# Will this change to a Trainium2 kernel pass its check?

The kernel runs 4 model parts in a row (lintf, samvit, mingru, tinystar) on the 8 cores of one Trainium2 chip. It is written with Tile and Bass and kept as a source tree under src/, which a build step joins into one file. The check builds it, runs it in the instruction-level simulator with the race detector on, and compares the outputs with a reference. The source before the change passes.

## The change

~~~diff
--- a/src/schedule.py
+++ b/src/schedule.py
@@ -58,7 +58,7 @@
             warm.spin(p, 0, 10)
             rows = exchange.swap(p, "rows", t("l.pair")[:, 0, :], t("l.pair")[:, 1, :], y)
             p.stream.through("s.far", after=rows.here)
-        with p.section("samvit"):
+        with p.section("samvit_mingru_tinystar"):
             s_attend.ahead(p)
             s_attend.prepare(p)
             qk, v = s_attend.stage(p, side)
@@ -71,9 +71,8 @@
             exchange.to_first(p, "y0", [(p.gathered["y0"], t("l.pair")[:, 1, :])], None)
             halves = exchange.scatter(p, "halves", t("s.halves"), t("s.part"), part, "R (m S j) c -> S (R m j) c", m=4, j=4)
             p.stream.through("m.gate", after=halves.here)
-        with p.section("mingru_tinystar"):
             p.act.engine.preload_act_table(FN.Silu)
-            piece, y1 = m_windows.stage(p, None)
+            piece, y1 = m_windows.stage(p, halves.there)
             pieces = exchange.gather(p, "pieces", t("m.pieces"), t("m.piece").rearrange("p k r -> p (k r)"), piece)
             p.stream.through("m.wo", after=pieces.here)
             ready = ahead(p)
~~~

## Review

The diff merges section "mingru_tinystar" into "samvit" and passes halves.there instead of None to m_windows.stage. What do the sections enclose in src/schedule.py around both hunks?

~~~text
$ cat -n src/schedule.py | sed -n '1,80p'
1	from contextlib import ExitStack
2	from src.common import consts, exchange, outputs, slots, warm
3	from src.common.isa import ALU, FN
4	from src.common.program import Program
5	from src.lintf import attend as l_attend
6	from src.lintf import loads as l_loads
7	from src.lintf import mix as l_mix
8	from src.lintf import mlp as l_mlp
9	from src.lintf import plan as l_plan
10	from src.mingru import loads as m_loads
11	from src.mingru import mlp as m_mlp
12	from src.mingru import plan as m_plan
13	from src.mingru import scan as m_scan
14	from src.mingru import windows as m_windows
15	from src.samvit import attend as s_attend
16	from src.samvit import loads as s_loads
17	from src.samvit import mlp as s_mlp
18	from src.samvit import plan as s_plan
19	from src.samvit import scores as s_scores
20	from src.tinystar import attend as t_attend
21	from src.tinystar import keys as t_keys
22	from src.tinystar import loads as t_loads
23	from src.tinystar import mlp as t_mlp
24	from src.tinystar import plan as t_plan
25	from src.tinystar import query as t_query
26	from src.tinystar import total as t_total
27	PLAN = [*consts.PLAN, *slots.PLAN, *l_plan.PLAN, *s_plan.PLAN, *m_plan.PLAN, *t_plan.PLAN]
28	def fill(p, core):
29	    first, second = s_loads.batches(p, core)
30	    m_own, m_late = m_loads.batches(p)
31	    vec, kn, vn, t_first, t_late = t_loads.batches(p, core)
32	    small, gates, wo = m_own[:1], m_own[1:4], m_own[4:]
33	    gate, up, down = m_late
34	    for batches in (first, second, gates, [kn], small, [vec], [gate, up], wo, [down], t_first, [vn], t_late):
35	        p.stream.add(batches)
36	def ahead(p):
37	    ready = m_scan.ahead(p)
38	    t_query.ahead(p)
39	    p.dve.tensor_scalar(p.t("t.eighth"), p.t("t.rows")[0:2, :], 0.125, None, ALU.mult)
40	    return ready
41	def run(tc, ins, outs):
42	    with ExitStack() as stack, tc.manual_schedule():
43	        p = Program(tc, ins, outs, PLAN, stack)
44	        t, nc = p.t, p.nc
45	        p.stream.add(l_loads.batches(p))
46	        side = nc.vector.snap(nc.vector.partition_id() // 4)
47	        p.gathered = slots.gathered(p)
48	        with p.section("lintf"):
49	            p.stream.through("l.rows2")
50	            core = nc.sync.partition_id()
51	            fill(p, core)
52	            consts.make(p)
53	            nc.gpsimd.remote_dma_hostgen_rebase()
54	            k, mine = l_attend.stage(p)
55	            states = exchange.gather(p, "states", t("l.states"), t("l.mine").rearrange("p j f -> p (j f)"), mine)
56	            p.stream.through("s.rows", after=states.here)
57	            y = l_mlp.stage(p, l_mix.stage(p, k, states))
58	            warm.spin(p, 0, 10)
59	            rows = exchange.swap(p, "rows", t("l.pair")[:, 0, :], t("l.pair")[:, 1, :], y)
60	            p.stream.through("s.far", after=rows.here)
61	        with p.section("samvit"):
62	            s_attend.ahead(p)
63	            s_attend.prepare(p)
64	            qk, v = s_attend.stage(p, side)
65	            m_windows.prepare(p)
66	            mT = s_scores.stage(p, qk, v)
67	            heads = exchange.swap(p, "heads", t("s.other"), t("s.mT").rearrange("p j r -> p (j r)"), mT)
68	            p.stream.through("s.down1", after=heads.here)
69	            s_mlp.early(p, mT)
70	            part = s_mlp.stage(p, heads)
71	            exchange.to_first(p, "y0", [(p.gathered["y0"], t("l.pair")[:, 1, :])], None)
72	            halves = exchange.scatter(p, "halves", t("s.halves"), t("s.part"), part, "R (m S j) c -> S (R m j) c", m=4, j=4)
73	            p.stream.through("m.gate", after=halves.here)
74	        with p.section("mingru_tinystar"):
75	            p.act.engine.preload_act_table(FN.Silu)
76	            piece, y1 = m_windows.stage(p, None)
77	            pieces = exchange.gather(p, "pieces", t("m.pieces"), t("m.piece").rearrange("p k r -> p (k r)"), piece)
78	            p.stream.through("m.wo", after=pieces.here)
79	            ready = ahead(p)
80	            t_keys.turn(p, range(0, 12), (4, 5, 6, 7), t_keys.double(p))
~~~

The merged section would run from s_attend.ahead at line 62 on, with m_windows.stage at line 76 in it; the lines after 80 are not shown. Program is imported at line 4 from src.common.program. What does p.section do on entry and exit: a barrier, a pool release, a semaphore clear?

~~~text
$ cat -n src/common/program.py | sed -n '1,70p'
1	from contextlib import contextmanager
2	from src.common.arena import Arena
3	from src.common.lanes import EPOCH, Lane
4	from src.common.stream import Stream
5	class Bank:
6	    def __init__(self, ap):
7	        self.ap, self.free = ap, None
8	class Program:
9	    def __init__(self, tc, ins, outs, plan, stack):
10	        self.tc, self.nc = tc, tc.nc
11	        nc = tc.nc
12	        self.ins = {k: v[tuple(slice(None) for _ in v.shape)] for k, v in ins.items()}
13	        self.outs = [v[:, :] for v in outs]
14	        engines = dict(pe=nc.tensor, act=nc.scalar, dve=nc.vector, pool=nc.gpsimd)
15	        self.lanes = {k: Lane(k, e, tc.alloc_semaphore("lane_" + k)) for k, e in engines.items()}
16	        self.pe, self.act, self.dve, self.pool = (self.lanes[k] for k in engines)
17	        self.arena = Arena(tc, plan, stack)
18	        self.pairs = self.arena.pairs
19	        self.bank = [Bank(self.pairs[i // 2][:, i % 2, :]) for i in range(8)]
20	        self.stream = Stream(self)
21	        self.entered = False
22	    def t(self, name):
23	        return self.arena.ap(name)
24	    @contextmanager
25	    def section(self, name):
26	        done = {}
27	        EPOCH[0] += 1
28	        with self.tc.tile_critical(name=name, done=done):
29	            for lane in self.lanes.values():
30	                lane.begin()
31	            for bank in self.bank:
32	                bank.free = None
33	            self.stream.begin()
34	            self.foreign = []
35	            yield
36	            self.stream.finish(done)
37	            for sem, count, ap in self.foreign:
38	                done.setdefault((sem, count), []).append(whole(ap))
39	            for lane in self.lanes.values():
40	                assert lane.covered, f"{name}: the last instructions of {lane.name} raise nothing"
41	                if lane.count:
42	                    done.setdefault((lane.sem, lane.count), []).extend(whole(a) for a in lane.touched.values())
43	def whole(ap):
44	    t = ap.tensor
45	    return t[tuple(slice(None) for _ in t.shape)]
~~~

section opens a tile_critical with lanes begun, bank.free cleared and, at its end, done counts published per semaphore; the merge drops one such boundary. Lane and EPOCH come from src.common.lanes (line 3). What do lane.begin, marks and epochs do?

~~~text
$ cat -n src/common/lanes.py | sed -n '1,80p'
1	EPOCH = [0]
2	class Mark:
3	    def __init__(self, sem, count):
4	        self.sem, self.count, self.epoch = sem, count, EPOCH[0]
5	class Quiet:
6	    def __init__(self, lane):
7	        self.lane = lane
8	    def __getattr__(self, op):
9	        return lambda *args, **how: self.lane.issue(op, False, args, how)
10	class Lane:
11	    def __init__(self, name, engine, sem):
12	        self.name, self.engine, self.sem = name, engine, sem
13	        self.quiet = Quiet(self)
14	        self.begin()
15	    def begin(self):
16	        self.count, self.covered, self.seen, self.touched = 0, True, {}, {}
17	    def after(self, *marks):
18	        for m in marks:
19	            if isinstance(m, (list, tuple)):
20	                self.after(*m)
21	            elif m is not None and m.epoch == EPOCH[0] and self.seen.get(id(m.sem), 0) < m.count:
22	                self.engine.wait_ge(m.sem, m.count)
23	                self.seen[id(m.sem)] = m.count
24	        return self
25	    def issue(self, op, marked, args, how):
26	        for a in (*args, *how.values()):
27	            tensor = getattr(a, "tensor", None)
28	            if tensor is not None and tensor.name not in self.touched:
29	                self.touched[tensor.name] = a
30	        inst = getattr(self.engine, op)(*args, **how)
31	        self.covered = marked
32	        if not marked:
33	            return None
34	        inst.then_inc(self.sem, 1)
35	        self.count += 1
36	        return Mark(self.sem, self.count)
37	    def __getattr__(self, op):
38	        return lambda *args, **how: self.issue(op, True, args, how)
~~~

begin zeroes the counts, and after drops marks of another epoch (line 21); the wait on halves.there, and each mark of samvit, stays live once merged, while the old boundary no longer gives any order between the two parts. Line 76 calls m_windows.stage: which tiles does it touch, and under which waits?

~~~text
$ cat -n src/mingru/windows.py | sed -n '1,70p'
1	from src.common.isa import ALU, FN
2	from src.common.mm import chain
3	from src.common.turn import bf16, turn
4	from src.common.vectors import FOUR
5	from src.mingru import config as C
6	N = C.OWN
7	def prepare(p):
8	    t, ident = p.t, p.t("ident")
9	    p.pool.tensor_tensor(t("m.fold"), ident[:, 0:64], ident[:, 64:128], ALU.add)
10	    p.pool.tensor_copy(t("m.order")[:, 0 : C.CRIT], ident[:N, C.REST : C.ROWS])
11	    p.pool.tensor_copy(t("m.order")[:, C.CRIT : C.ROWS], ident[:N, 0 : C.REST])
12	def stage(p, halves):
13	    t, fold, src = p.t, p.t("m.fold"), p.t("s.halves")
14	    low, twin, high = p.bank[0], p.bank[1], p.bank[2]
15	    a = chain(p, low.ap[:N, :], [(fold, src[:, 0:512])], [halves, low.free])
16	    b = chain(p, twin.ap[:N, :], [(fold, src[:, 0:512])], twin.free)
17	    c = chain(p, high.ap[:N, 0:256], [(fold, src[:, 512:768])], high.free)
18	    y = p.dve.after(a).tensor_copy(t("m.y1")[:, 0:512], low.ap[:N, :])
19	    total, root = t("m.total")[:, 0:1], t("m.total")[:, 1:2]
20	    s = p.act.after(b).activation(t("m.junk"), twin.ap[:N, :], FN.Square, accum_out=total)
21	    s = p.dve.after(s).tensor_scalar(root, total, 1.0 / C.WIDTH, C.EPS, ALU.mult, ALU.add)
22	    s = p.pool.after(s).tensor_tensor(root, root, t("half")[:N, :], ALU.pow)
23	    xn = p.dve.after(y, s).scalar_tensor_tensor(t("m.xn"), t("m.y1")[:, 0:512], root, t("m.ga"), ALU.mult, ALU.mult)
24	    c = p.act.after(c).copy(t("m.y1")[:, 512:768], high.ap[:N, 0:256])
25	    (m,) = turn(p, t("m.xn"), (3,), (FOUR,), xn)
26	    turned = bf16(p.bank[3])[:, 0 : 4 * N].rearrange("p (k r) -> p k r", k=4)
27	    piece = p.dve.after(m).tensor_copy(t("m.piece"), turned[:, :, 0 : C.SENT])
28	    low.free, twin.free, high.free, p.bank[3].free = y, s, c, piece
29	    return piece, c
~~~

The merged section drops one boundary, and line 72 makes halves with exchange.scatter, whose there is the new argument. The line 65 call m_windows.prepare precedes it. What do swap, to_first, scatter and gather in src/common/exchange.py signal as here and there, and on which semaphores?

~~~text
$ cat -n src/common/exchange.py | sed -n '1,80p'
1	from concourse.libnrt import CoreAddress, get_dma_mask_from_physical, logical_to_physical_core_id
2	from concourse.replica_groups import get_cc_xor_peer_info
3	from src.common.isa import GROUP
4	from src.common.lanes import Mark
5	CORES_PER_NODE = 128
6	TO_FIRST = 4 * 16 + 4 * 8
7	class Sent:
8	    def __init__(self, here, there):
9	        self.here, self.there = here, there
10	def _semaphores(p, name):
11	    return [p.tc.alloc_semaphore(f"{name}_{end}", fresh=True) for end in ("in", "out")]
12	def _track(p, arrived, n, dst, sent, m, src):
13	    p.foreign += [(arrived, n, dst), (sent, m, src)]
14	    return Sent(Mark(sent, m), Mark(arrived, n))
15	def flat(marks):
16	    if isinstance(marks, (list, tuple)):
17	        return [m for part in marks for m in flat(part)]
18	    return [] if marks is None else [marks]
19	def _broadcast(p, name, dst, src, ready, **how):
20	    arrived, sent = _semaphores(p, name)
21	    pool, last = p.nc.gpsimd, flat(ready)
22	    p.pool.after(last[:-1])
23	    if not p.entered:
24	        how["bir_kernel_barrier"], p.entered = GROUP, True
25	    trigger = pool.remote_dma_broadcast_einops(dst, src, remote_sem=arrived, local_sem=sent, **how)
26	    if last:
27	        trigger.wait_op(last[-1].sem, last[-1].count, "sem-ge")
28	    return _track(p, arrived, trigger.ins.remote_sem_inc(), dst, sent, pool.remote_dma_broadcast_local_sem_inc, src)
29	def gather(p, name, every, mine, ready):
30	    return _broadcast(p, name, every, mine, ready, repeat="R p f -> S p R f")
31	def scatter(p, name, out, mine, ready, pattern="R p S f -> S p R f", **sizes):
32	    return _broadcast(p, name, out, mine, ready, rearrange=pattern, sizes=sizes or None)
33	def swap(p, name, theirs, mine, ready):
34	    arrived, sent = _semaphores(p, name)
35	    pool = p.nc.gpsimd
36	    for arm in pool.switch_core_id(n=CORES_PER_NODE):
37	        peer = get_cc_xor_peer_info(arm.logical, 4)
38	        pool.wait_ge(ready.sem, ready.count)
39	        pool.remote_dma(theirs, mine, remote_sem=arrived, local_sem=sent, pid=peer.peer_pid, routing_id=peer.peer_routing_id, dma_engine_mask=peer.peer_dma_mask)
40	    n = bin(peer.peer_dma_mask).count("1")
41	    return _track(p, arrived, n, theirs, sent, n, mine)
42	def to_first(p, name, pieces, ready):
43	    arrived, sent = _semaphores(p, name)
44	    pool = p.nc.gpsimd
45	    for arm in pool.switch_core_id(n=CORES_PER_NODE):
46	        rank = arm.logical % 8
47	        here, there = (logical_to_physical_core_id(k) for k in (arm.logical, arm.logical - rank))
48	        first, mask = CoreAddress.from_physical(there), get_dma_mask_from_physical(here, there)
49	        for m in flat(ready):
50	            pool.wait_ge(m.sem, m.count)
51	        for gathered, mine in pieces:
52	            pool.remote_dma(gathered[:, rank, :], mine, remote_sem=arrived, local_sem=sent, pid=first.pnc, routing_id=first.rid, dma_engine_mask=mask)
53	        own = len(pieces) * bin(mask).count("1")
54	        if rank:
55	            pool.nop().then_inc(arrived, len(pieces) * TO_FIRST)
56	        if own < len(pieces) * 16:
57	            pool.nop().then_inc(sent, len(pieces) * 16 - own)
58	    for gathered, mine in pieces:
59	        p.foreign += [(arrived, len(pieces) * TO_FIRST, gathered), (sent, len(pieces) * 16, mine)]
~~~

Windows line 15 waits on halves and low.free; no mark of m.fold (pool, line 9), m.ga (line 23) or half is named in the stage, so a data race may open on one of them, or on banks 0 to 3 and the shared tiles. exchange gives arrival marks. Lines 30 and 32 of schedule take small from m_loads.batches: where is m.ga loaded?

~~~text
$ cat -n src/mingru/loads.py | sed -n '1,40p'
1	from src.common.stream import Batch
2	from src.common.vectors import pieces, tall_loads, tiled
3	from src.mingru import config as C
4	def batches(p):
5	    i, t = (lambda n: p.ins["mingru_" + n]), p.t
6	    plain = lambda name, src: Batch("m." + name, pieces(t("m." + name), i(src).rearrange("(k p) n -> p k n", p=128), 0, i(src).shape[0] // 128, 4))
7	    split = lambda name, src: Batch("m." + name, pieces(t("m." + name), tiled(i(src)), 0, 4, 1))
8	    w = lambda name, src: Batch("m." + name, [(t("m." + name), tiled(i(src)))])
9	    row = lambda n: i(n).rearrange("(a n) -> a n", a=1)
10	    small = Batch("m.vec", tall_loads([i("b_u"), i("b_f")], t("m.vec")) + [
11	        (t("m.rows"), row("b_o")),
12	        (t("m.ga"), row("g_a").to_broadcast([C.OWN, C.WIDTH])),
13	        (t("m.gm"), row("g_m").to_broadcast([C.ROWS, C.WIDTH])),
14	    ])
15	    own = [small, w("wf", "w_f"), w("wu", "w_u"), w("wy", "w_y"), plain("wo", "w_o")]
16	    return own, [split("gate", "w_mgate"), split("up", "w_mup"), plain("down", "w_mdown")]
~~~

The last result puts m.ga in batch m.vec; the waits of windows lines 15 to 27 name no load mark. Program line 4 takes Stream from src.common.stream, and its begin and finish bracket a section. When is a batch issued by through, who waits for it, and which loads does finish publish to the next section?

~~~text
$ cat -n src/common/stream.py | sed -n '1,70p'
1	from src.common.isa import F32
2	from src.common.lanes import Mark
3	RING = 32
4	IN_FLIGHT = 4_000_000
5	LARGE = 60_000
6	class Batch:
7	    def __init__(self, name, loads, queue="sync"):
8	        self.name, self.loads, self.queue = name, loads, queue
9	class Stream:
10	    def __init__(self, program):
11	        self.nc = program.nc
12	        self.ring = [program.tc.alloc_semaphore(f"load{i}") for i in range(RING)]
13	        self.order, self.issued = [], 0
14	        self.begin()
15	    def begin(self):
16	        self.count, self.live, self.done, self.flying = [0] * RING, {}, [], []
17	    def add(self, batches):
18	        self.order += batches
19	    def through(self, name, after=None):
20	        self.hold(after)
21	        while True:
22	            batch = self.order.pop(0)
23	            self.issue(batch)
24	            if batch.name == name:
25	                return
26	    def hold(self, mark):
27	        if mark is not None:
28	            self.nc.sync.wait_ge(mark.sem, mark.count)
29	    def issue(self, batch):
30	        large = size_of(batch.loads[0][0]) >= LARGE
31	        groups = [[load] for load in batch.loads] if large else [batch.loads]
32	        self.live[batch.name] = [self.load(group, getattr(self.nc, batch.queue)) for group in groups]
33	    def load(self, loads, engine):
34	        slot = self.issued % RING
35	        self.issued += 1
36	        if self.count[slot]:
37	            engine.wait_ge(self.ring[slot], self.count[slot])
38	        self.count[slot] += 16 * len(loads)
39	        mark = Mark(self.ring[slot], self.count[slot])
40	        if engine is self.nc.sync:
41	            self.make_room(sum(size_of(dst) for dst, _ in loads), mark)
42	        for dst, src in loads:
43	            engine.dma_start(out=dst, in_=src).then_inc(self.ring[slot], 16)
44	        self.done += [(mark, dst) for dst, _ in loads]
45	        return mark
46	    def make_room(self, size, mark):
47	        while self.flying and sum(n for n, _ in self.flying) + size > IN_FLIGHT:
48	            _, oldest = self.flying.pop(0)
49	            self.nc.sync.wait_ge(oldest.sem, oldest.count)
50	        self.flying.append((size, mark))
51	    def mark(self, *names):
52	        return [self.live.get(n) for n in names]
53	    def finish(self, done):
54	        for mark, ap in self.done:
55	            t = ap.tensor
56	            done.setdefault((mark.sem, mark.count), []).append(t[tuple(slice(None) for _ in t.shape)])
57	def size_of(ap):
58	    n = 4 if ap.dtype == F32 else 2
59	    for k in ap.shape:
60	        n *= k
61	    return n
~~~

m.ga lies in batch m.vec (loads lines 10 to 14), added after second, gates and kn; windows line 23 takes no mark of it, and finish publishes loads at a section's end. Program line 17 builds the Arena: do tiles share bytes there?

~~~text
$ cat -n src/common/arena.py | sed -n '1,70p'
1	from concourse import mybir
2	from src.common.isa import BF16, F32
3	STAGES = ("l_attend", "l_mlp", "s_attend", "s_mlp", "m_scan", "m_gates", "m_mlp", "t_attend", "t_mlp", "t_sum")
4	SIZES = {
5	    "const": 19968,
6	    "w1": 49152,
7	    "w2": 61440,
8	    "w3": 11264,
9	    "w4": 27648,
10	    "recv": 17664,
11	    "act": 22528,
12	}
13	START = {}
14	for _name, _size in SIZES.items():
15	    START[_name] = sum(SIZES[k] for k in START)
16	TOTAL = sum(SIZES.values())
17	WIDTH = {BF16: 2, F32: 4}
18	def pack(region, start, span, items):
19	    out, at = [], start
20	    for name, shape, dtype in items:
21	        free = WIDTH[dtype]
22	        for n in shape[1:]:
23	            free *= n
24	        out.append((name, START[region] + at, free, shape, dtype, (STAGES.index(span[0]), STAGES.index(span[1]))))
25	        at += (free + 31) // 32 * 32
26	    assert at <= SIZES[region], f"{region}: {at} bytes packed, {SIZES[region]} in the region"
27	    return out
28	def check(plan):
29	    assert len({p[0] for p in plan}) == len(plan), "two tensors of one name"
30	    for i, (a, at, n, _, _, span) in enumerate(plan):
31	        for b, bt, m, _, _, other in plan[:i]:
32	            if at < bt + m and bt < at + n and span[0] <= other[1] and other[0] <= span[1]:
33	                raise AssertionError(f"{a} and {b} share bytes in one stage")
34	class Arena:
35	    def __init__(self, tc, plan, stack):
36	        check(plan)
37	        nc = self.nc = tc.nc
38	        base = (nc.sbuf_base + 63) // 64 * 64
39	        pad = base - nc.sbuf_base
40	        stack.enter_context(nc.sbuf_tensor("arena", [128, TOTAL + pad], mybir.dt.uint8))
41	        self.plan = {p[0]: p for p in plan}
42	        self.base, self.placed = base, {}
43	        self.pairs = [stack.enter_context(nc.psum_tensor(f"pair{i}", [128, 2, 512], F32)) for i in range(4)]
44	    def ap(self, name):
45	        if name not in self.placed:
46	            _, at, _, shape, dtype, _ = self.plan[name]
47	            self.placed[name] = self.nc.alloc_sbuf_tensor_at(name, list(shape), dtype, offset=self.base + at)
48	        t = self.placed[name]
49	        return t[tuple(slice(None) for _ in shape_of(t))]
50	def shape_of(t):
51	    return t.shape
~~~

The stream shows m.vec issued by whichever through call next pops past it, so the names s.far and s.down1 matter, as do the placements of m. tiles. Where are s.far, s.down1, m.ga, m.y1, m.fold, m.total, m.junk, m.xn, m.piece and s.halves named in src?

~~~text
$ grep -rnE 'far|down1|m\.vec|m\.ga|m\.y1|m\.fold|m\.total|m\.junk|m\.xn|m\.piece|s\.halves|"(ga|y1|fold|total|junk|xn|pieces?|halves)"' src
src/samvit/mlp.py:23:        x1 = chain(p, out, [(other[:, k, :], t("s.far")[:, k, C.COLS[c]]) for k in range(3)], [heads.there, p.stream.mark("s.far")], part="next")
src/samvit/plan.py:18:        ("s.far", (128, 3, 768), BF16),
src/samvit/loads.py:20:        Batch("s.far", [(t("s.far"), pick(1 - half))]),
src/schedule.py:60:            p.stream.through("s.far", after=rows.here)
src/schedule.py:68:            p.stream.through("s.down1", after=heads.here)
src/schedule.py:72:            halves = exchange.scatter(p, "halves", t("s.halves"), t("s.part"), part, "R (m S j) c -> S (R m j) c", m=4, j=4)
src/schedule.py:73:            p.stream.through("m.gate", after=halves.here)
src/schedule.py:77:            pieces = exchange.gather(p, "pieces", t("m.pieces"), t("m.piece").rearrange("p k r -> p (k r)"), piece)
src/schedule.py:91:            exchange.to_first(p, "y1y2", [(p.gathered["y1"], t("m.y1")), (p.gathered["y2"], t("m.y2"))], [y1, y2])
src/schedule.py:102:            outputs.by_fours(p, p.outs[1], p.gathered["y1"], 0, 16, 0)
src/common/slots.py:7:    ("s.halves", (128, 768), BF16),
src/common/slots.py:8:    ("m.pieces", (128, 8, 192), BF16),
src/common/slots.py:14:OUTPUTS = {"y0": (128, 8, 512), "y1": (64, 8, 768), "y2": (40, 8, 512)}
src/mingru/windows.py:9:    p.pool.tensor_tensor(t("m.fold"), ident[:, 0:64], ident[:, 64:128], ALU.add)
src/mingru/windows.py:13:    t, fold, src = p.t, p.t("m.fold"), p.t("s.halves")
src/mingru/windows.py:18:    y = p.dve.after(a).tensor_copy(t("m.y1")[:, 0:512], low.ap[:N, :])
src/mingru/windows.py:19:    total, root = t("m.total")[:, 0:1], t("m.total")[:, 1:2]
src/mingru/windows.py:20:    s = p.act.after(b).activation(t("m.junk"), twin.ap[:N, :], FN.Square, accum_out=total)
src/mingru/windows.py:23:    xn = p.dve.after(y, s).scalar_tensor_tensor(t("m.xn"), t("m.y1")[:, 0:512], root, t("m.ga"), ALU.mult, ALU.mult)
src/mingru/windows.py:24:    c = p.act.after(c).copy(t("m.y1")[:, 512:768], high.ap[:N, 0:256])
src/mingru/windows.py:25:    (m,) = turn(p, t("m.xn"), (3,), (FOUR,), xn)
src/mingru/windows.py:27:    piece = p.dve.after(m).tensor_copy(t("m.piece"), turned[:, :, 0 : C.SENT])
src/mingru/mlp.py:16:    chain(p, residual(p), [(t("m.order"), t("m.y1")[:, 0:512]), bias_row(p, t("m.rows"), 0, ALL, C.ROWS)], p.bank[RESIDUAL].free, part="first")
src/mingru/mlp.py:28:    m = mean_square(p, residual(p), t("m.xn2"), t("root")[:, 1:2], root, C.EPS, x1)
src/mingru/mlp.py:29:    xn = p.dve.after(m).scalar_tensor_tensor(t("m.xn2"), residual(p), root[:rows, :], t("m.gm"), ALU.mult, ALU.mult)
src/mingru/mlp.py:30:    (m,) = turn(p, t("m.xn2"), (0,), (FOUR,), xn)
src/mingru/mlp.py:35:        for b, w in ((gb, t("m.gate")), (ub, t("m.up"))):
src/mingru/mlp.py:38:                m = chain(p, p.bank[b].ap[:, n * rows : n * rows + rows], [(w[:, k, j * 128 : j * 128 + 128], t("m.h2T")[:, k, :]) for k in range(4)], [h2, p.stream.mark("m.gate", "m.up"), p.bank[b].free])
src/mingru/plan.py:6:        ("m.vec", (2, 128), BF16),
src/mingru/plan.py:9:        ("m.ga", (64, 512), BF16),
src/mingru/plan.py:11:        ("m.fold", (128, 64), BF16),
src/mingru/plan.py:21:        ("m.gate", (128, 4, 1536), BF16),
src/mingru/plan.py:25:    *pack("act", 0, (A, T), [("m.y1", (64, 768), BF16)]),
src/mingru/plan.py:27:        ("m.total", (64, 2), F32),
src/mingru/plan.py:28:        ("m.junk", (64, 512), BF16),
src/mingru/plan.py:29:        ("m.xn", (64, 512), BF16),
src/mingru/plan.py:30:        ("m.piece", (128, 4, 48), BF16),
src/mingru/plan.py:41:        ("m.xn2", (40, 512), BF16),
src/mingru/loads.py:10:    small = Batch("m.vec", tall_loads([i("b_u"), i("b_f")], t("m.vec")) + [
src/mingru/loads.py:12:        (t("m.ga"), row("g_a").to_broadcast([C.OWN, C.WIDTH])),
(42 lines in all)
~~~

The grep places m.ga, m.fold, m.total and m.xn in src/mingru/plan.py, and Batch s.far at samvit/loads.py line 20; no literal Batch named s.down1 appeared. If s.down1 stands in first or second, m.vec follows it and is issued at line 73 at the latest. What do first and second hold?

~~~text
$ cat -n src/samvit/loads.py | sed -n '1,45p'
1	from concourse import bass
2	from src.common.stream import Batch
3	from src.common.vectors import pieces, tall_loads, tiled, wide_loads
4	from src.samvit import config as C
5	def batches(p, core):
6	    i, t = (lambda n: p.ins["samvit_" + n]), p.t
7	    w = lambda name, src: Batch("s." + name, list(zip((t("s." + name)[:, 0:4, :], t("s." + name)[:, 4:6, :]), tiled(i(src), joined=True))))
8	    half = core // 4
9	    halves = i("w_o").rearrange("(a k p) n -> a p k n", a=2, p=128)
10	    pick = lambda a: halves[bass.ds(a, 1), :, :, :].rearrange("a p k n -> (a p) k n")
11	    up, down = tiled(i("w_up")), tiled(i("w_down"))
12	    first = [
13	        Batch("s.vec", wide_loads([i(n) for n in C.WIDE], t("s.wide")) + tall_loads([i(n) for n in C.TALL], t("s.tall")) + wide_loads([i("b_up")], t("s.bias"))),
14	        Batch("s.rows", wide_loads([i(n) for n in C.ROWS], t("s.rows"))),
15	        Batch("s.hank", [(t("s.hank"), bass.AP(i("pos_bias").tensor, 384, [[1, 128], [1023, 6], [1, 128]]))]),
16	        w("wq", "w_q"),
17	        w("wk", "w_k"),
18	        w("wv", "w_v"),
19	        Batch("s.own", [(t("s.own"), pick(half))]),
20	        Batch("s.far", [(t("s.far"), pick(1 - half))]),
21	        *[Batch(f"s.up{c}", pieces(t("s.up"), up, 2 * c, 2 * c + 2, 1)) for c in range(3)],
22	    ]
23	    return first, [
24	        *[Batch(f"s.down{c}", pieces(t("s.down"), down, 6 * c, 6 * c + 6, 2)) for c in range(2)],
25	    ]
~~~

Placement decides what m.ga, m.total, m.junk and m.xn overlay: the arena (lines 40 to 47) puts tensors at fixed offsets and check compares byte ranges and stage spans. The grep pointed to src/mingru/plan.py lines 6 to 41. Which region, offset and span does each m. tile of the windows stage have?

~~~text
$ cat -n src/mingru/plan.py | sed -n '1,50p'
1	from src.common.arena import pack
2	from src.common.isa import BF16, F32
3	FIRST, A, G, M, T = "l_attend", "m_scan", "m_gates", "m_mlp", "t_attend"
4	PLAN = [
5	    *pack("const", 1024, ("s_attend", M), [
6	        ("m.vec", (2, 128), BF16),
7	        ("m.cols", (128, 3), F32),
8	        ("m.rows", (1, 512), BF16),
9	        ("m.ga", (64, 512), BF16),
10	        ("m.gm", (40, 512), BF16),
11	        ("m.fold", (128, 64), BF16),
12	        ("m.order", (64, 40), BF16),
13	    ]),
14	    *pack("w3", 0, (FIRST, M), [
15	        ("m.wy", (128, 4, 128), BF16),
16	        ("m.wu", (128, 4, 128), BF16),
17	        ("m.wf", (128, 4, 128), BF16),
18	        ("m.wo", (128, 8, 512), BF16),
19	    ]),
20	    *pack("w1", 0, ("s_attend", M), [
21	        ("m.gate", (128, 4, 1536), BF16),
22	        ("m.up", (128, 4, 1536), BF16),
23	        ("m.down", (128, 12, 512), BF16),
24	    ]),
25	    *pack("act", 0, (A, T), [("m.y1", (64, 768), BF16)]),
26	    *pack("act", 2048, (A, M), [
27	        ("m.total", (64, 2), F32),
28	        ("m.junk", (64, 512), BF16),
29	        ("m.xn", (64, 512), BF16),
30	        ("m.piece", (128, 4, 48), BF16),
31	    ]),
32	    *pack("act", 5120, (A, M), [
33	        ("m.th", (128, 320), F32),
34	        ("m.keep", (128, 320), F32),
35	        ("m.feed", (128, 320), F32),
36	        ("m.trail", (128, 320), F32),
37	        ("m.side", (128, 320), F32),
38	        ("m.g", (128, 8, 40), BF16),
39	    ]),
40	    *pack("act", 12288, (A, T), [
41	        ("m.xn2", (40, 512), BF16),
42	        ("m.h2T", (128, 4, 40), BF16),
43	        ("m.sg", (128, 12, 40), F32),
44	        ("m.hid", (128, 12, 40), BF16),
45	        ("m.y2", (40, 512), BF16),
46	        ("m.yT", (128, 4, 40), BF16),
47	    ]),
48	]
~~~

s.down1 ends second (samvit/loads line 24), so m.vec is issued within the merged section, after line 68 and at line 73 at the latest; plan line 9 puts m.ga in const at a span from s_attend, and the 40 printed lines of the grep's 42 show no mark of m.vec. Which report does the simulator give: a race or an unwritten read?

~~~text
$ grep -rnE '(race_detect|RaceDetect|[Dd]ata race|[Uu]ninitiali[sz]ed|unwritten|detect_race)' lib/concourse
(library or docs, not printed)
~~~

m.ga decides: loaded by the sync queue, read by vector behind y and s. Does the check report that pair as a race?

## Verdict

1. The change merges mingru_tinystar into samvit, so the finish of samvit's loads (stream.py 53-56, program.py 36) and the boundary no longer precede m_windows.stage; it passes halves.there instead.
2. s.halves: windows.py 15 waits on halves.there; lines 16 and 17 follow on PE. This wait replaces the boundary for the arrival of s.halves.
3. m.ga: it belongs to batch m.vec (loads.py 10-14). fill's order is first, second, gates, kn, small, vec, gate; s.down1 ends second (samvit/loads.py 24). So m.vec is issued in the merged section, after line 68 of schedule.py and at line 73 at the latest. windows.py 23 reads m.ga on DVE after y and s, whose chain comes from halves.there, bank.free marks and const half. It names no load mark; stream.mark is not called there. Previously the section boundary, fed by done, likely supplied that wait. Now nothing read orders the DMA write before the read.
4. m.fold: Pool writes it at windows.py 9; PE has no mark of it. The scatter trigger stands later on Pool and waits for part, so arrival likely covers it; open.
5. m.y1, m.total, m.junk and m.xn lie in act; the earlier tenants and their readers were not read; open.
6. Banks: marks in bank.free survive now; the settings in samvit were not read; open.
7. m.ga weighs most: a data race. An unwritten-read report is the alternative, as the order of the checks was not shown.

Forecast: data race.

## The check

~~~text
tile_stack_lintf_samvit_mingru_tinystar.py: 46 modules, 1580 lines
E   concourse.bass_interp.WorkerRaceCondition: Worker process crashed during simulation: 1 (exit code 1), 2 (exit code 1), 3 (exit code 1), 4 (exit code 1), 5 (exit code 1), 6 (exit code 1), 7 (exit code 1), 8 (exit code 1)
E   Worker 1 raised bass_rust.RaceCondition: Single-core race (core 0)
E   READ(timed_kernel/m.ga_142) without proper synchronization with prior op WRITE(timed_kernel/m.ga_142) that updates load17 to 176, but this READ only waited on load17 >= 112. The prior op is SDMA packets on HWDGE queue of SP (qSPDynamicHW) engines 0,1,2,3,4,5,6,7,8,9,10,11,12,13,14,15 (#61 on engine 0).
E   Prior Instruction I-1708 :  SP DMACopy out=[dt.bfloat16@timed_kernel/m.ga_142_set:[[512, 64], [1, 512]]] in=[dt.bfloat16@mingru_g_a_set:[[0, 64], [1, 512]]] queue=qSPDynamicHW mode=Copy oob_is_err=True cce_op=AluOpType.bypass single_packet=False ant_dge_precooked=False  update:S[load17]+=16 layer=timed_kernel
E   Current Instruction I-2332 : DVE TensorScalarPtr wait:S[load2]>=48 out=[dt.bfloat16@timed_kernel/m.xn_2331_set:[[512, 64], [1, 512]]] in=[dt.bfloat16@timed_kernel/m.y1_2319_set:[[768, 64], [1, 512]], dt.float32@timed_kernel/m.total_2321_set+1:[[2, 64], [1, 1]], dt.bfloat16@timed_kernel/m.ga_142_set:[[512, 64], [1, 512]]] op0=AluOpType.mult reverse0=False op1=AluOpType.mult reverse1=False apply_transpose=False is_tensor_scalar_addr=False is_scalar_tensor_tensor=True is_tensor_tensor_scan=False negate_second_output=False  update:S[lane_dve]++1 layer=timed_kernel
E   Prior WRITE AP: PhysicalAccessPattern(ap=[[512, 64], [1, 512]], offset=0, dtype=dt.bfloat16, dynamic_ap_info=None, memref='timed_kernel/m.ga_142', memsetref='timed_kernel/m.ga_142_set', shape_register=None, bass_ap=None)
E   Current READ AP: PhysicalAccessPattern(ap=[[512, 64], [1, 512]], offset=0, dtype=dt.bfloat16, dynamic_ap_info=None, memref='timed_kernel/m.ga_142', memsetref='timed_kernel/m.ga_142_set', shape_register=None, bass_ap=None)
E   Shadow view of prior WRITE:811
E   Shadow view of current READ:811
E   Prior Instruction Traceback:
E     File "test_sim_stack_lintf_samvit_mingru_tinystar.py", line 1161, in test_tile_stack_lintf_samvit_mingru_tinystar
E       _rtest()
E     File "test_sim_stack_lintf_samvit_mingru_tinystar.py", line 867, in test_tile_stack_lintf_samvit_mingru_tinystar
E       _ret = tile_stack_lintf_samvit_mingru_tinystar_kernel(tc, ins, outs)
E     File "src/main.py:16, in tile_stack_lintf_samvit_mingru_tinystar_kernel
E       schedule__run(tc, ins, outs)
E     File "src/schedule.py:70, in schedule__run
E       part = samvit_mlp__stage(p, heads)
E     File "src/samvit/mlp.py:46, in samvit_mlp__stage
E       p.stream.through("t.vec", after=h2[0])
E     File "src/common/stream.py:23, in through
E       self.issue(batch)
E     File "src/common/stream.py:32, in issue
E       self.live[batch.name] = [self.load(group, getattr(self.nc, batch.queue)) for group in groups]
E     File "src/common/stream.py:43, in load
E       engine.dma_start(out=dst, in_=src).then_inc(self.ring[slot], 16)
E   Current Instruction Traceback:
E     File "test_sim_stack_lintf_samvit_mingru_tinystar.py", line 1161, in test_tile_stack_lintf_samvit_mingru_tinystar
E       _rtest()
E     File "test_sim_stack_lintf_samvit_mingru_tinystar.py", line 867, in test_tile_stack_lintf_samvit_mingru_tinystar
E       _ret = tile_stack_lintf_samvit_mingru_tinystar_kernel(tc, ins, outs)
E     File "src/main.py:16, in tile_stack_lintf_samvit_mingru_tinystar_kernel
E       schedule__run(tc, ins, outs)
E     File "src/schedule.py:75, in schedule__run
E       piece, y1 = mingru_windows__stage(p, halves.there)
E     File "src/mingru/windows.py:23, in mingru_windows__stage
E       xn = p.dve.after(y, s).scalar_tensor_tensor(t("m.xn"), t("m.y1")[:, 0:512], root, t("m.ga"), common_isa__ALU.mult, common_isa__ALU.mult)
E     File "src/common/lanes.py:38, in <lambda>
E       return lambda *args, **how: self.issue(op, True, args, how)
E     File "src/common/lanes.py:30, in issue
E       inst = getattr(self.engine, op)(*args, **how)
E   caused by RuntimeError: in instruction I-2332: OpDebugInfo(OpDebugInfoData { op_name: None, tensorizer_id: None, filename: Some("tile_stack_lintf_samvit_mingru_tinystar.py"), lineno: Some(94), bass_funcname: Some("common_lanes__Lane.issue"), kernel_name: Some("test_tile_stack_lintf_samvit_mingru_tinystar:timed_kernel"), 
E   (The other workers' errors are in this exception's `raised`, and on stderr.)
1 failed
~~~

## Finding the cause

It does: I-2332 on DVE reads m.ga having waited load17 to 112 against 176. By the traceback, samvit/mlp.py line 46, through t.vec, issues m.vec, before schedule.py line 73. Other loads issued there may be bare too. Which reads in src take a stream mark?

~~~text
$ grep -rnE 'stream\.(mark|through)|Batch\(' src
src/tinystar/query.py:11:    columns(p, t("t.cols"), parts, 3, p.stream.mark("t.vec"), p.act)
src/tinystar/query.py:14:    pool.after(p.stream.mark("t.vec")).tensor_copy(t("t.sel"), t("t.pick"))
src/tinystar/query.py:38:    p.doubled = p.dve.after(p.stream.mark("t.wk")).tensor_copy(t("t.wk")[:, :, 1, :], t("t.wk")[:, :, 0, :])
src/tinystar/query.py:39:    p.stream.through("t.down", after=hT)
src/tinystar/query.py:42:        q = chain(p, qb.ap[:, j * B : j * B + B], cols_by(t("t.hT"), t("t.wq"), slice(j * 128, j * 128 + 128)), [hT, p.stream.mark("t.wq")])
src/tinystar/query.py:65:    v = chain(p, vb.ap[:B, 0:64], steps, [hT, vb.free, p.stream.mark("t.wv")])
src/tinystar/query.py:81:    p.bank[bank].free = p.dve.after(m, p.stream.mark("t.vn")).tensor_copy(dst, src)
src/tinystar/mlp.py:12:    m = turned_product(p, p.bank[1], t("t.wo"), [(k, t("t.mT")[:, k, :]) for k in range(6)], B, 6, [mT, p.stream.mark("t.wo")], onto=True)
src/tinystar/mlp.py:28:    hid = up_gelu(p, t("t.hid"), x, t("t.up"), t("t.cols"), C.BIAS_UP, (0, 1, 2), h2s.there, [p.stream.mark("t.up")] * 3, per_bank=1)
src/tinystar/mlp.py:31:        steps = [(t("t.sel"), t("t.x1")[:, C.COLS[c]]), bias_row(p, t("t.eighth"), C.ROW_DOWN, C.COLS[c], C.TOTAL)] + [(t("t.hid")[:, j, :], t("t.down")[:, j, C.COLS[c]], hid[j], p.stream.mark("t.down")) for j in range(3)]
src/tinystar/loads.py:25:    plain = lambda name, src: Batch("t." + name, [(t("t." + name), i(src).rearrange("(k p) n -> p k n", p=128))])
src/tinystar/loads.py:29:        Batch("t.vec", wide_loads([i(n) for n in C.WIDE], t("t.wide")) + tall_loads([i(n) for n in C.TALL], t("t.tall")) + wide_loads([i("b_up")], t("t.bias")) + [
src/tinystar/loads.py:37:        Batch("t.kn", cache(p, core, "k", t("t.kn"))),
src/tinystar/loads.py:38:        Batch("t.vn", cache(p, core, "v", t("t.vn"))),
src/tinystar/loads.py:40:    first = [Batch("t.wq", split(t("t.wq"), "w_q")), Batch("t.wk", split(t("t.wk")[:, :, 0, :], "w_k")), Batch("t.wv", split(t("t.wv"), "w_v"))]
src/tinystar/loads.py:41:    return *own, first, [plain("wo", "w_o"), Batch("t.up", [(t("t.up"), tiled(i("w_up")))]), Batch("t.down", [(t("t.down"), tiled(i("w_down")))])]
src/tinystar/attend.py:41:            lane = p.pe.after(m, p.stream.mark("t.vn"), v if j == 5 else None, p.bank[MIX].free)
src/samvit/mlp.py:23:        x1 = chain(p, out, [(other[:, k, :], t("s.far")[:, k, C.COLS[c]]) for k in range(3)], [heads.there, p.stream.mark("s.far")], part="next")
src/samvit/mlp.py:46:    p.stream.through("t.vec", after=h2[0])
src/samvit/mlp.py:47:    hid = up_gelu(p, t("s.hid"), t("s.h2T"), t("s.up"), t("s.cols"), C.BIAS_UP, (0, 1, 6, 7), h2, [p.stream.mark("s.up0", "s.up1", "s.up2")] * 3)
src/samvit/mlp.py:50:        steps += [(t("s.hid")[:, j, :], t("s.down")[:, j, C.COLS[c]], hid[j], p.stream.mark(f"s.down{j // 6}")) for j in range(12)]
src/samvit/loads.py:7:    w = lambda name, src: Batch("s." + name, list(zip((t("s." + name)[:, 0:4, :], t("s." + name)[:, 4:6, :]), tiled(i(src), joined=True))))
src/samvit/loads.py:13:        Batch("s.vec", wide_loads([i(n) for n in C.WIDE], t("s.wide")) + tall_loads([i(n) for n in C.TALL], t("s.tall")) + wide_loads([i("b_up")], t("s.bias"))),
src/samvit/loads.py:14:        Batch("s.rows", wide_loads([i(n) for n in C.ROWS], t("s.rows"))),
src/samvit/loads.py:15:        Batch("s.hank", [(t("s.hank"), bass.AP(i("pos_bias").tensor, 384, [[1, 128], [1023, 6], [1, 128]]))]),
src/samvit/loads.py:19:        Batch("s.own", [(t("s.own"), pick(half))]),
src/samvit/loads.py:20:        Batch("s.far", [(t("s.far"), pick(1 - half))]),
src/samvit/loads.py:21:        *[Batch(f"s.up{c}", pieces(t("s.up"), up, 2 * c, 2 * c + 2, 1)) for c in range(3)],
src/samvit/loads.py:24:        *[Batch(f"s.down{c}", pieces(t("s.down"), down, 6 * c, 6 * c + 6, 2)) for c in range(2)],
src/samvit/attend.py:13:    columns(p, p.t("s.cols"), parts, 1, p.stream.mark("s.vec"), p.act)
src/samvit/attend.py:50:    p.stream.through("s.up2", after=hT[0])
src/schedule.py:49:            p.stream.through("l.rows2")
src/schedule.py:56:            p.stream.through("s.rows", after=states.here)
src/schedule.py:60:            p.stream.through("s.far", after=rows.here)
src/schedule.py:68:            p.stream.through("s.down1", after=heads.here)
src/schedule.py:73:            p.stream.through("m.gate", after=halves.here)
src/schedule.py:77:            p.stream.through("m.wo", after=pieces.here)
src/schedule.py:83:            p.stream.through("m.down", after=trail.here)
src/schedule.py:88:            p.stream.through("t.vn")
src/mingru/mlp.py:25:    x1 = onto(p, turned_product(p, p.bank[2], t("m.wo"), steps, rows, 4, [trail.there, p.stream.mark("m.wo")]), 2)
(68 lines in all)
~~~

The grep (cut at 40 of 68 lines) shows t.vec marked in query.py lines 11 and 14, samvit's stages marking s.vec, s.far, s.up and s.down, and no mark of m.vec. schedule.py line 37 calls m_scan.ahead, after windows. Which m. loads does src/mingru/scan.py read, on which engines, and do they wait?

~~~text
$ cat -n src/mingru/scan.py | sed -n '1,80p'
1	from src.common.isa import ALU, FN
2	from src.common.mm import chain
3	from src.common.vectors import columns
4	from src.mingru import config as C
5	def ahead(p):
6	    t = p.t
7	    m = columns(p, t("m.cols")[:, 0:2], [(t("m.vec"), [slice(0, 128)])], 2, p.stream.mark("m.vec"), p.act)
8	    return p.pool.after(m).tensor_scalar(t("m.cols")[:, 2:3], t("m.cols")[:, 1:2], C.SHIFT, 0.5, ALU.add, ALU.mult)
9	def stage(p, pieces, columns_ready):
10	    t, cols = p.t, p.t("m.cols")
11	    f, u, y = (p.bank[b].ap[:, 0 : C.LENGTH] for b in (4, 5, 6))
12	    x = t("m.pieces").rearrange("p r (k m j) -> p k m r j", k=4, j=4)
13	    over = lambda w: [(w[:, k, :], x[:, k, 0:10, :, :]) for k in range(4)]
14	    mf, mu, my = chain(p, f, over(t("m.wf")), [pieces.there, p.stream.mark("m.wf", "m.wu", "m.wy"), [p.bank[b].free for b in (4, 5, 6)]]), chain(p, u, over(t("m.wu"))), chain(p, y, over(t("m.wy")))
15	    th, keep, feed, trail, side = (t("m." + n) for n in ("th", "keep", "feed", "trail", "side"))
16	    a = p.act.after(mf, columns_ready).activation(th, f, FN.Tanh, bias=cols[:, 2:3], scale=0.5)
17	    k = p.dve.after(a).tensor_scalar(keep, th, 0.5, 0.5, ALU.mult, ALU.add)
18	    b = p.pool.after(a).tensor_scalar(feed, th, -0.5, 0.5, ALU.mult, ALU.add)
19	    d = p.dve.after(mu, b).scalar_tensor_tensor(feed, u, cols[:, 0:1], feed, ALU.add, ALU.mult)
20	    s = p.act.after(my).activation(side, y, FN.Silu)
21	    d = p.dve.after(k, d).tensor_tensor_scan(trail, keep, feed, 0.0, ALU.mult, ALU.add)
22	    split = lambda x, first, n: x[:, first : first + 8 * n].rearrange("p (m s j) -> p s m j", s=8, j=4)
23	    for dst, first, n in ((slice(0, C.CRIT), 8 * C.REST, C.CRIT), (slice(C.CRIT, C.ROWS), 0, C.REST)):
24	        out = t("m.g")[:, :, dst].rearrange("p s (m j) -> p s m j", j=4)
25	        m = p.dve.after(d, s).tensor_tensor(out, split(trail, first, n), split(side, first, n), ALU.mult)
26	    return m
~~~

Beside scan, schedule line 38 calls t_query.ahead, whose lines 11 and 14 carry t.vec marks while schedule line 39 reads t.rows on DVE bare. In src/tinystar/query.py, which engine waits for t.vec before that DVE read?

~~~text
$ cat -n src/tinystar/query.py | sed -n '1,60p'
1	from src.common.isa import ALU, FN
2	from src.common.mm import bias_col, bias_row, chain, cols_by, rows_by
3	from src.common.norm import centred, statistics
4	from src.common.turn import bf16
5	from src.common.vectors import JOINED, REPEATED, SIX, columns, hidden
6	from src.tinystar import config as C
7	B = C.SEQS
8	def ahead(p):
9	    t, pool = p.t, p.pool
10	    parts = [(t("t.wide"), JOINED), (t("t.wide"), SIX), (t("t.tall"), [slice(0, 128)]), (t("t.bias"), hidden(3))]
11	    columns(p, t("t.cols"), parts, 3, p.stream.mark("t.vec"), p.act)
12	    pool.tensor_copy(t("t.swap")[:, 0:64], t("ident")[:, 64:128])
13	    pool.tensor_copy(t("t.swap")[:, 64:128], t("ident")[:, 0:64])
14	    pool.after(p.stream.mark("t.vec")).tensor_copy(t("t.sel"), t("t.pick"))
15	def prepare(p):
16	    pool, t = p.pool, p.t
17	    p.act.engine.preload_act_table(FN.Exp)
18	    p.zeros = [pool.memset(t("t.qq"), 0.0), pool.memset(t("t.pr")[:, :, 1, 320:384], 0.0)]
19	def affine(p, out, src, tiles, gain, bias, mark):
20	    four = p.t("t.cols")[:, tiles : tiles + 24].rearrange("p (k v) -> p k v", v=4)
21	    column = lambda v: four[:, :, v : v + 1].to_broadcast([128, 6, B])
22	    m = p.dve.after(mark).tensor_tensor(p.t("t.hf"), src, column(gain), ALU.mult)
23	    return p.dve.after(m).tensor_tensor(out, p.t("t.hf"), column(bias), ALU.add)
24	def turned(p, xn, tiles, bank, mark):
25	    dst = bf16(p.bank[bank])[:, 0 : 6 * B]
26	    for n, s in enumerate(tiles):
27	        lane = p.pe.after(mark, p.bank[bank].free)
28	        m = (lane if n == 5 else lane.quiet).transpose(dst[:, n * B : n * B + B], xn[:, s], p.t("ident")[:B, :B])
29	    return m, dst.rearrange("p (k r) -> p k r", k=6)
30	def stage(p, y2):
31	    t, cols = p.t, p.t("t.cols")
32	    x = t("m.y2")[:B, :]
33	    root = statistics(p, x, C.CHUNKS, t("stat"), t("mean"), t("root")[:, 0:1], C.EPS, y2)
34	    xn = centred(p, t("t.xn")[:, 0:512], x, t("mean"), t("root")[:, 0:1], root)
35	    m, src = turned(p, t("t.xn")[:, 0:512], REPEATED, 0, xn)
36	    hT = affine(p, t("t.hT"), src, C.TILES_A, C.GAIN_A, C.BIAS_A, m)
37	    p.bank[0].free = hT
38	    p.doubled = p.dve.after(p.stream.mark("t.wk")).tensor_copy(t("t.wk")[:, :, 1, :], t("t.wk")[:, :, 0, :])
39	    p.stream.through("t.down", after=hT)
40	    q, qb = None, p.bank[1]
41	    for j in range(6):
42	        q = chain(p, qb.ap[:, j * B : j * B + B], cols_by(t("t.hT"), t("t.wq"), slice(j * 128, j * 128 + 128)), [hT, p.stream.mark("t.wq")])
43	    out = qb.ap[:, 0 : 6 * B].rearrange("p (k r) -> p k r", k=6)
44	    bias = cols[:, C.BIAS_Q : C.BIAS_Q + 6].rearrange("p (k a) -> p k a", a=1).to_broadcast([128, 6, B])
45	    q = p.dve.after(q).tensor_tensor(t("t.hf"), out, bias, ALU.add)
46	    q = p.dve.after(q).tensor_scalar(t("t.qT"), t("t.hf"), C.SCALE, None, ALU.mult)
47	    s = chain(p, p.bank[0].ap[:, 0 : 6 * B], [(t("t.swap"), t("t.qT").rearrange("p k r -> p (k r)"))], [q, p.bank[0].free])
48	    swapped = p.bank[0].ap[:, 0 : 6 * B].rearrange("p (k r) -> p k r", k=6)
49	    marks = []
50	    for lo, even, odd in ((0, t("t.qT"), swapped), (64, swapped, t("t.qT"))):
51	        for first, src in ((0, even), (6, odd)):
52	            dst, part = t("t.qq")[lo : lo + 64, :, first : first + 6], src[lo : lo + 64, :, :].rearrange("p k r -> p r k")
53	            marks.append(p.act.after(s, p.zeros).copy(dst, part) if src is swapped else p.dve.after(s, p.zeros).tensor_copy(dst, part))
54	    p.bank[0].free = marks
55	    return marks, new_key(p, hT), new_rows(p, hT)
56	def new_key(p, hT):
57	    t, kb = p.t, p.bank[2]
58	    wk = t("t.wk").rearrange("p k a e -> p k (a e)")
59	    k = chain(p, kb.ap[:, 0:B], cols_by(t("t.hT"), wk, slice(0, 128)) + [bias_col(p, t("t.rows"), C.ROW_K, slice(0, 128), B)], [hT, p.doubled])
60	    kb.free = p.act.after(k).copy(t("t.kT")[64:128, :, 2, 64], kb.ap[64:128, 0:B])
~~~

query.py bears on t.vec; the calls beyond schedule line 80 were not shown before, nor the old section end. What does src/schedule.py call after t_keys.turn, and in what order do the tinystar and mingru stages run?

~~~text
$ cat -n src/schedule.py | sed -n '60,110p'
60	            p.stream.through("s.far", after=rows.here)
61	        with p.section("samvit_mingru_tinystar"):
62	            s_attend.ahead(p)
63	            s_attend.prepare(p)
64	            qk, v = s_attend.stage(p, side)
65	            m_windows.prepare(p)
66	            mT = s_scores.stage(p, qk, v)
67	            heads = exchange.swap(p, "heads", t("s.other"), t("s.mT").rearrange("p j r -> p (j r)"), mT)
68	            p.stream.through("s.down1", after=heads.here)
69	            s_mlp.early(p, mT)
70	            part = s_mlp.stage(p, heads)
71	            exchange.to_first(p, "y0", [(p.gathered["y0"], t("l.pair")[:, 1, :])], None)
72	            halves = exchange.scatter(p, "halves", t("s.halves"), t("s.part"), part, "R (m S j) c -> S (R m j) c", m=4, j=4)
73	            p.stream.through("m.gate", after=halves.here)
74	            p.act.engine.preload_act_table(FN.Silu)
75	            piece, y1 = m_windows.stage(p, halves.there)
76	            pieces = exchange.gather(p, "pieces", t("m.pieces"), t("m.piece").rearrange("p k r -> p (k r)"), piece)
77	            p.stream.through("m.wo", after=pieces.here)
78	            ready = ahead(p)
79	            t_keys.turn(p, range(0, 12), (4, 5, 6, 7), t_keys.double(p))
80	            warm.spin(p, 1, 4)
81	            g = m_scan.stage(p, pieces, ready)
82	            trail = exchange.scatter(p, "trail", t("m.gT"), t("m.g"), g)
83	            p.stream.through("m.down", after=trail.here)
84	            m_mlp.early(p)
85	            warm.spin(p, 1, 10)
86	            y2 = m_mlp.stage(p, trail)
87	            t_query.prepare(p)
88	            p.stream.through("t.vn")
89	            q, k, v = t_query.stage(p, y2)
90	            exchange.to_first(p, "y1y2", [(p.gathered["y1"], t("m.y1")), (p.gathered["y2"], t("m.y2"))], [y1, y2])
91	            mT = t_attend.stage(p, q, k, v)
92	            h2 = t_mlp.project(p, mT)
93	            h2s = exchange.gather(p, "h2s", t("t.h2s"), t("t.h2T").rearrange("p k r -> p (k r)"), h2)
94	            warm.spin(p, 6, 10)
95	            p.stream.hold(h2s.here)
96	            part = t_mlp.stage(p, h2s)
97	            shares = exchange.scatter(p, "shares", t("t.shares"), t("t.part"), part, "R p (S c) -> S p R c")
98	            exchange.gather(p, "all", t("t.all"), t("t.y"), t_total.stage(p, shares))
99	        with tc.If(core == 0):
100	            outputs.by_rank(p, p.outs[0], p.gathered["y0"])
101	            outputs.by_fours(p, p.outs[1], p.gathered["y1"], 0, 16, 0)
102	            outputs.by_fours(p, p.outs[2], p.gathered["y2"], 7, 3, 0)
103	            outputs.by_fours(p, p.outs[2], p.gathered["y2"], 0, 7, 3)
104	        nc.scalar.dma_start(out=p.outs[3], in_=t("t.all").rearrange("p s c -> p (s c)"))
~~~

t_keys.turn at schedule line 79 likely reads t.kn, and m.wf, m.wu, m.wy lie in gates. Which lines of src name these tiles or the rows and columns of the vec batches?

~~~text
$ grep -rnE 't\.kn|m\.wf|m\.wu|m\.wy|m\.gm|m\.rows|m\.vec|m\.cols|t\.rows|t\.pick|t\.g[a-z]*"|t\.wide|t\.tall|t\.bias' src
src/tinystar/query.py:10:    parts = [(t("t.wide"), JOINED), (t("t.wide"), SIX), (t("t.tall"), [slice(0, 128)]), (t("t.bias"), hidden(3))]
src/tinystar/query.py:14:    pool.after(p.stream.mark("t.vec")).tensor_copy(t("t.sel"), t("t.pick"))
src/tinystar/query.py:59:    k = chain(p, kb.ap[:, 0:B], cols_by(t("t.hT"), wk, slice(0, 128)) + [bias_col(p, t("t.rows"), C.ROW_K, slice(0, 128), B)], [hT, p.doubled])
src/tinystar/query.py:64:    steps = rows_by(t("t.hT"), t("t.wv"), slice(0, 64)) + [bias_row(p, t("t.rows"), C.ROW_V, slice(0, 64), B)]
src/tinystar/plan.py:6:        ("t.wide", (4, 768), BF16),
src/tinystar/plan.py:8:        ("t.tall", (6, 128), BF16),
src/tinystar/plan.py:13:        ("t.bias", (1, 384), BF16),
src/tinystar/plan.py:14:        ("t.rows", (4, 768), BF16),
src/tinystar/plan.py:16:        ("t.pick", (12, 96), F32),
src/tinystar/plan.py:19:        ("t.kn", (128, 12, 6, 64), BF16),
src/tinystar/loads.py:29:        Batch("t.vec", wide_loads([i(n) for n in C.WIDE], t("t.wide")) + tall_loads([i(n) for n in C.TALL], t("t.tall")) + wide_loads([i("b_up")], t("t.bias")) + [
src/tinystar/loads.py:30:            (t("t.rows")[0:1, :], row("b_o")),
src/tinystar/loads.py:31:            (t("t.rows")[1:2, :], row("b_down")),
src/tinystar/loads.py:32:            (t("t.rows")[2:3, 0:64], row("b_k")),
src/tinystar/loads.py:33:            (t("t.rows")[2:3, 64:128], row("b_k")),
src/tinystar/loads.py:34:            (t("t.rows")[3:4, 0:64], row("b_v")),
src/tinystar/loads.py:35:            (t("t.pick"), table[bass.ds(core, 1), :, :].rearrange("a i n -> (a i) n")),
src/tinystar/loads.py:37:        Batch("t.kn", cache(p, core, "k", t("t.kn"))),
src/tinystar/residual.py:12:        bias = bias_col(p, t("t.rows"), C.ROW_O, slice(j * 128, j * 128 + 128), B)
src/tinystar/keys.py:9:            src = t("t.kn")[:, b, 2 * i : 2 * i + 2, :].rearrange("p j e -> p (j e)")
src/tinystar/keys.py:15:    return p.dve.tensor_copy(t("t.kn")[64:128, :, 5, :], t("t.kn")[0:64, :, 5, :])
src/schedule.py:39:    p.dve.tensor_scalar(p.t("t.eighth"), p.t("t.rows")[0:2, :], 0.125, None, ALU.mult)
src/mingru/mlp.py:16:    chain(p, residual(p), [(t("m.order"), t("m.y1")[:, 0:512]), bias_row(p, t("m.rows"), 0, ALL, C.ROWS)], p.bank[RESIDUAL].free, part="first")
src/mingru/mlp.py:29:    xn = p.dve.after(m).scalar_tensor_tensor(t("m.xn2"), residual(p), root[:rows, :], t("m.gm"), ALU.mult, ALU.mult)
src/mingru/plan.py:6:        ("m.vec", (2, 128), BF16),
src/mingru/plan.py:7:        ("m.cols", (128, 3), F32),
src/mingru/plan.py:8:        ("m.rows", (1, 512), BF16),
src/mingru/plan.py:10:        ("m.gm", (40, 512), BF16),
src/mingru/plan.py:15:        ("m.wy", (128, 4, 128), BF16),
src/mingru/plan.py:16:        ("m.wu", (128, 4, 128), BF16),
src/mingru/plan.py:17:        ("m.wf", (128, 4, 128), BF16),
src/mingru/loads.py:10:    small = Batch("m.vec", tall_loads([i("b_u"), i("b_f")], t("m.vec")) + [
src/mingru/loads.py:11:        (t("m.rows"), row("b_o")),
src/mingru/loads.py:13:        (t("m.gm"), row("g_m").to_broadcast([C.ROWS, C.WIDTH])),
src/mingru/scan.py:7:    m = columns(p, t("m.cols")[:, 0:2], [(t("m.vec"), [slice(0, 128)])], 2, p.stream.mark("m.vec"), p.act)
src/mingru/scan.py:8:    return p.pool.after(m).tensor_scalar(t("m.cols")[:, 2:3], t("m.cols")[:, 1:2], C.SHIFT, 0.5, ALU.add, ALU.mult)
src/mingru/scan.py:10:    t, cols = p.t, p.t("m.cols")
src/mingru/scan.py:14:    mf, mu, my = chain(p, f, over(t("m.wf")), [pieces.there, p.stream.mark("m.wf", "m.wu", "m.wy"), [p.bank[b].free for b in (4, 5, 6)]]), chain(p, u, over(t("m.wu"))), chain(p, y, over(t("m.wy")))
~~~

scan.py lines 7 and 14 mark m.vec and the gates. m.ga on DVE is bare; so is t.rows on DVE at schedule line 39, as query.py line 11 marks t.vec outside DVE. keys.py line 15 copies t.kn on DVE bare in the grep. How do keys.turn and double order that copy and the transposes?

~~~text
$ cat -n src/tinystar/keys.py | sed -n '1,40p'
1	from src.common.turn import bf16
2	def turn(p, seqs, banks, ready=None):
3	    t = p.t
4	    for n, b in enumerate(seqs):
5	        bank = p.bank[banks[n % len(banks)]]
6	        dst = bf16(bank)[:, 0:384]
7	        for i in range(3):
8	            lane = p.pe.after(ready, bank.free)
9	            src = t("t.kn")[:, b, 2 * i : 2 * i + 2, :].rearrange("p j e -> p (j e)")
10	            m = (lane if i == 2 else lane.quiet).transpose(dst[:, i * 128 : i * 128 + 128], src, t("ident"))
11	        out = t("t.kT")[:, b, :, :].rearrange("p i n -> p (i n)")
12	        bank.free = p.dve.after(m).tensor_copy(out, dst) if n % 2 else p.act.after(m).copy(out, dst)
13	def double(p):
14	    t = p.t
15	    return p.dve.tensor_copy(t("t.kn")[64:128, :, 5, :], t("t.kn")[0:64, :, 5, :])
~~~

keys bears on t.kn; m.y1, m.total and m.junk lie in act at 0 and 2048, and s.part, the source of the scatter at schedule line 72, may lie there. Where does src/samvit/plan.py place s.part and the other s. tiles?

~~~text
$ cat -n src/samvit/plan.py | sed -n '1,60p'
1	from src.common.arena import pack
2	from src.common.isa import BF16, F32
3	FIRST, A, M = "l_attend", "s_attend", "s_mlp"
4	PLAN = [
5	    *pack("const", 7360, (FIRST, M), [
6	        ("s.wide", (4, 768), BF16),
7	        ("s.tall", (6, 128), BF16),
8	        ("s.cols", (128, 78), F32),
9	        ("s.bias", (1, 1536), BF16),
10	        ("s.rows", (3, 768), BF16),
11	        ("s.half", (3, 768), BF16),
12	    ]),
13	    *pack("w2", 0, (FIRST, M), [
14	        ("s.wq", (128, 6, 384), BF16),
15	        ("s.wk", (128, 6, 384), BF16),
16	        ("s.wv", (128, 6, 384), BF16),
17	        ("s.own", (128, 3, 768), BF16),
18	        ("s.far", (128, 3, 768), BF16),
19	        ("s.up", (128, 6, 1536), BF16),
20	        ("s.down", (128, 12, 768), BF16),
21	        ("s.hank", (128, 6, 128), BF16),
22	    ]),
23	    *pack("act", 0, (A, M), [
24	        ("s.x", (128, 1, 512), BF16),
25	        ("s.xn", (128, 768), BF16),
26	        ("s.mT", (128, 3, 128), BF16),
27	    ]),
28	    *pack("act", 4096, (A, M), [
29	        ("s.hT", (128, 6, 128), BF16),
30	        ("s.qT", (128, 3, 128), BF16),
31	        ("s.kT", (128, 3, 128), BF16),
32	        ("s.v", (128, 6, 64), BF16),
33	        ("s.top", (128, 2, 3), F32),
34	        ("s.sum", (128, 2, 3), F32),
35	        ("s.pr", (128, 2, 3, 128), BF16),
36	        ("s.prT", (128, 2, 3, 128), BF16),
37	    ]),
38	    *pack("act", 11392, (A, M), [
39	        ("s.xh", (128, 768), F32),
40	        ("s.h2T", (128, 6, 128), BF16),
41	        ("s.hid", (128, 12, 128), BF16),
42	        ("s.part", (128, 768), BF16),
43	    ]),
44	]
~~~

The samvit plan covers one side of the act bytes; tinystar tiles written early in the merged section, such as t.cols, t.sel, t.eighth and t.kn, may also overlay samvit tiles that lost the boundary. Where does src/tinystar/plan.py place them and from which stage?

~~~text
$ cat -n src/tinystar/plan.py | sed -n '1,70p'
1	from src.common.arena import pack
2	from src.common.isa import BF16, F32
3	FIRST, A, M, S = "l_attend", "t_attend", "t_mlp", "t_sum"
4	PLAN = [
5	    *pack("const", 4608, ("s_attend", S), [
6	        ("t.wide", (4, 768), BF16),
7	        ("t.cols", (128, 60), F32),
8	        ("t.tall", (6, 128), BF16),
9	        ("t.sel", (12, 96), BF16),
10	        ("t.swap", (128, 128), BF16),
11	    ]),
12	    *pack("const", 15616, (FIRST, S), [
13	        ("t.bias", (1, 384), BF16),
14	        ("t.rows", (4, 768), BF16),
15	        ("t.eighth", (2, 768), BF16),
16	        ("t.pick", (12, 96), F32),
17	    ]),
18	    *pack("w4", 0, (FIRST, A), [
19	        ("t.kn", (128, 12, 6, 64), BF16),
20	        ("t.vn", (128, 12, 6, 64), BF16),
21	        ("t.kT", (128, 12, 3, 128), BF16),
22	    ]),
23	    *pack("w1", 36864, ("s_attend", A), [
24	        ("t.wq", (128, 6, 768), BF16),
25	        ("t.wk", (128, 6, 2, 64), BF16),
26	        ("t.wv", (128, 6, 64), BF16),
27	    ]),
28	    *pack("w2", 20480, ("m_scan", S), [
29	        ("t.wo", (128, 6, 768), BF16),
30	        ("t.up", (128, 6, 384), BF16),
31	        ("t.down", (128, 3, 768), BF16),
32	    ]),
33	    *pack("act", 2048, (A, S), [
34	        ("t.xn", (12, 768), BF16),
35	        ("t.hT", (128, 6, 12), BF16),
36	        ("t.hf", (128, 6, 12), F32),
37	        ("t.qT", (128, 6, 12), BF16),
38	        ("t.qq", (128, 12, 32), BF16),
39	        ("t.yT", (128, 6, 12), BF16),
40	        ("t.vnew", (12, 64), BF16),
41	        ("t.top", (128, 3), F32),
42	        ("t.tot", (128, 3, 2), F32),
43	        ("t.inv", (128, 3), F32),
44	        ("t.mix", (128, 3, 64), BF16),
45	        ("t.mT", (128, 6, 12), BF16),
46	        ("t.h2T", (128, 6, 12), BF16),
47	        ("t.x1", (12, 768), BF16),
48	        ("t.hid", (128, 3, 96), BF16),
49	    ]),
50	    *pack("w2", 0, (A, S), [
51	        ("t.pr", (128, 3, 2, 384), BF16),
52	        ("t.prT", (128, 3, 6, 128), BF16),
53	    ]),
54	    *pack("w2", 9216, (M, S), [
55	        ("t.part", (96, 768), BF16),
56	        ("t.y", (96, 96), BF16),
57	    ]),
58	]
~~~

Beside the two plans, l.pair stays the source of the y0 send at schedule line 71, and s.halves stands in src/common/slots.py by the earlier grep. Which regions hold the recv tiles and the gathered slots?

~~~text
$ cat -n src/common/slots.py | sed -n '1,40p'
1	from src.common.arena import pack
2	from src.common.isa import BF16
3	PLAN = pack("recv", 0, ("l_attend", "t_sum"), [
4	    ("l.states", (128, 8, 260), BF16),
5	    ("l.pair", (128, 2, 512), BF16),
6	    ("s.other", (128, 384), BF16),
7	    ("s.halves", (128, 768), BF16),
8	    ("m.pieces", (128, 8, 192), BF16),
9	    ("m.gT", (128, 8, 40), BF16),
10	    ("t.h2s", (128, 8, 72), BF16),
11	    ("t.shares", (96, 8, 96), BF16),
12	    ("t.all", (96, 8, 96), BF16),
13	])
14	OUTPUTS = {"y0": (128, 8, 512), "y1": (64, 8, 768), "y2": (40, 8, 512)}
15	def gathered(p):
16	    return {n: p.nc.dram_tensor("gathered_" + n, list(s), BF16)[:, :, :] for n, s in OUTPUTS.items()}
~~~

s.part and s.halves lie clear of the early m. tiles: s.part ends at 11392+3072+1536+3072+1536=20608, starts at 19072, past m.yT. keys.py line 15 and schedule line 39 are bare. PE reads m.rows and t.rows only behind columns, if that waits on PE: does columns pass its mark to PE?

~~~text
$ grep -rnE 'def columns|p\.pe\.after|lane\.after|\.after\(|bank\[|chain\(' src/common/vectors.py
26:def columns(p, cols, parts, bank, ready, lane):
27:    dst = p.bank[bank].ap.bitcast(BF16)
32:        lane_ = p.pe.after(ready, p.ident_ready, p.bank[bank].free)
36:    out = lane.after(m).copy(cols[:, 0:at], src) if lane is p.act else lane.after(m).tensor_copy(cols[:, 0:at], src)
37:    p.bank[bank].free = out
~~~

vectors.py line 32 makes PE wait on the mark, so m.rows and t.rows are covered there; on DVE the reads of m.ga, t.rows and t.kn stay bare. Bank marks at samvit's end and the m.down mark were not read. Does the kernel pass with the three waits?

The race detector names DVE instruction I-2332 (windows.py line 23), which reads m.ga after waiting load17 to 112, while the DMA I-1708 raises it to 176. samvit/mlp.py line 46 runs through t.vec, which also issues t.kn and m.vec, the batch of m.ga. In the old source that section ended before m_windows.stage, and stream.finish published these loads in done; removing the line p.section("mingru_tinystar") took that boundary away, and line 23 names only the marks y and s. Two more DVE reads have the same gap: t.rows at schedule.py line 39 and t.kn at keys.py line 15. The PE reads through columns wait on their mark (vectors.py line 32). The batches are live in the merged section, so stream.mark yields their marks.

~~~diff
--- a/src/mingru/windows.py
+++ b/src/mingru/windows.py
@@ -20,7 +20,7 @@
     s = p.act.after(b).activation(t("m.junk"), twin.ap[:N, :], FN.Square, accum_out=total)
     s = p.dve.after(s).tensor_scalar(root, total, 1.0 / C.WIDTH, C.EPS, ALU.mult, ALU.add)
     s = p.pool.after(s).tensor_tensor(root, root, t("half")[:N, :], ALU.pow)
-    xn = p.dve.after(y, s).scalar_tensor_tensor(t("m.xn"), t("m.y1")[:, 0:512], root, t("m.ga"), ALU.mult, ALU.mult)
+    xn = p.dve.after(y, s, p.stream.mark("m.vec")).scalar_tensor_tensor(t("m.xn"), t("m.y1")[:, 0:512], root, t("m.ga"), ALU.mult, ALU.mult)
     c = p.act.after(c).copy(t("m.y1")[:, 512:768], high.ap[:N, 0:256])
     (m,) = turn(p, t("m.xn"), (3,), (FOUR,), xn)
     turned = bf16(p.bank[3])[:, 0 : 4 * N].rearrange("p (k r) -> p k r", k=4)
--- a/src/schedule.py
+++ b/src/schedule.py
@@ -36,7 +36,7 @@
 def ahead(p):
     ready = m_scan.ahead(p)
     t_query.ahead(p)
-    p.dve.tensor_scalar(p.t("t.eighth"), p.t("t.rows")[0:2, :], 0.125, None, ALU.mult)
+    p.dve.after(p.stream.mark("t.vec")).tensor_scalar(p.t("t.eighth"), p.t("t.rows")[0:2, :], 0.125, None, ALU.mult)
     return ready
 def run(tc, ins, outs):
     with ExitStack() as stack, tc.manual_schedule():
--- a/src/tinystar/keys.py
+++ b/src/tinystar/keys.py
@@ -12,5 +12,5 @@
         bank.free = p.dve.after(m).tensor_copy(out, dst) if n % 2 else p.act.after(m).copy(out, dst)
 def double(p):
     t = p.t
-    return p.dve.tensor_copy(t("t.kn")[64:128, :, 5, :], t("t.kn")[0:64, :, 5, :])
+    return p.dve.after(p.stream.mark("t.kn")).tensor_copy(t("t.kn")[64:128, :, 5, :], t("t.kn")[0:64, :, 5, :])
 
~~~

The race on m.ga should be gone, and the kernel will likely pass. The waits follow DMA issues that stand earlier on the sync queue, so no cycle is likely. The likeliest remaining failure is another race on a tile or bank that the dropped boundary ordered.

~~~text
tile_stack_lintf_samvit_mingru_tinystar.py: 46 modules, 1580 lines
Relative error of output 0 in the simulator: 2.730e-03
Relative error of output 1 in the simulator: 4.127e-03
Relative error of output 2 in the simulator: 5.169e-03
Relative error of output 3 in the simulator: 6.181e-03
1 passed
~~~

The fix was run again with one part left out at a time (lines of the changed kernel):
- src/mingru/windows.py:23: needed; without it: E   concourse.bass_interp.WorkerRaceCondition: Worker process crashed during simulation: 1 (exit code 1), 3 (exit code 1), 4 (exit code 1), 5 (exit code 1), 6 (exit code 1), 7 (exit code 1)
- src/schedule.py:39: needed; without it: E   concourse.bass_interp.WorkerRaceCondition: Worker process crashed during simulation: 1 (exit code 1), 2 (exit code 1), 3 (exit code 1), 5 (exit code 1), 6 (exit code 1), 7 (exit code 1), 8 (exit c
- src/tinystar/keys.py:15: not needed, the check passes without it.

What is left of the fix, which passes:

~~~diff
--- a/src/mingru/windows.py
+++ b/src/mingru/windows.py
@@ -20,7 +20,7 @@
     s = p.act.after(b).activation(t("m.junk"), twin.ap[:N, :], FN.Square, accum_out=total)
     s = p.dve.after(s).tensor_scalar(root, total, 1.0 / C.WIDTH, C.EPS, ALU.mult, ALU.add)
     s = p.pool.after(s).tensor_tensor(root, root, t("half")[:N, :], ALU.pow)
-    xn = p.dve.after(y, s).scalar_tensor_tensor(t("m.xn"), t("m.y1")[:, 0:512], root, t("m.ga"), ALU.mult, ALU.mult)
+    xn = p.dve.after(y, s, p.stream.mark("m.vec")).scalar_tensor_tensor(t("m.xn"), t("m.y1")[:, 0:512], root, t("m.ga"), ALU.mult, ALU.mult)
     c = p.act.after(c).copy(t("m.y1")[:, 512:768], high.ap[:N, 0:256])
     (m,) = turn(p, t("m.xn"), (3,), (FOUR,), xn)
     turned = bf16(p.bank[3])[:, 0 : 4 * N].rearrange("p (k r) -> p k r", k=4)
--- a/src/schedule.py
+++ b/src/schedule.py
@@ -36,7 +36,7 @@
 def ahead(p):
     ready = m_scan.ahead(p)
     t_query.ahead(p)
-    p.dve.tensor_scalar(p.t("t.eighth"), p.t("t.rows")[0:2, :], 0.125, None, ALU.mult)
+    p.dve.after(p.stream.mark("t.vec")).tensor_scalar(p.t("t.eighth"), p.t("t.rows")[0:2, :], 0.125, None, ALU.mult)
     return ready
 def run(tc, ins, outs):
     with ExitStack() as stack, tc.manual_schedule():
~~~

## Why

With the sections merged, no section end stands between the load of m.ga on the SP queue (samvit/mlp.py line 46, through t.vec) and its DVE read at windows.py line 23, which named only the marks y and s. The race detector named m.ga: the read had waited for load17 >= 112, the write raises it to 176. With waits on m.vec there and on t.vec at schedule.py line 39 (t.rows) the check passed; leaving either out of the fix gave a WorkerRaceCondition, printed without a tile. The wait for t.kn at keys.py line 15 was not needed; the runs do not isolate why. Here the check passed when m.ga and t.rows each had a section end or a wait on the batch's mark between load and DVE read, and failed when at least one had neither.

Read before the verdict: src/schedule.py:1-80, src/common/program.py:1-70, src/common/lanes.py:1-80, src/mingru/windows.py:1-70, src/common/exchange.py:1-80, src/mingru/loads.py:1-40, src/common/stream.py:1-70, src/common/arena.py:1-70, src/samvit/loads.py:1-45, src/mingru/plan.py:1-50.
